# Will this change to a Trainium2 kernel pass its check?

The kernel runs 3 model parts in a row (cnx2, whispe, mpt1b) on the 8 cores of one Trainium2 chip. It is written with Tile and Bass and kept as a source tree under src/, which a build step joins into one file. The check builds it, runs it in the instruction-level simulator with the race detector on, and compares the outputs with a reference. The source before the change passes.

## The change

~~~diff
--- a/src/common/exchange.py
+++ b/src/common/exchange.py
@@ -5,12 +5,12 @@
     def slot(self):
         self.next += 1
         return self.cc.sems[self.next - 1]
-    def _send(self, dst, src, **how):
+    def _send(self, dst, src, alone=False, **how):
         sem = self.slot()
         inc = self.cc.remote_dma_broadcast_einops(dst, src, remote_sem=sem, **how)
-        self.cc.wait_inc(sem, inc, acquire=[dst])
-    def gather(self, dst, src, pattern, sizes=None):
-        self._send(dst, src, repeat=pattern, sizes=sizes)
+        self.cc.wait_inc(sem, inc, acquire=[dst], block_collective=alone)
+    def gather(self, dst, src, pattern, sizes=None, alone=False):
+        self._send(dst, src, alone, repeat=pattern, sizes=sizes)
     def scatter(self, dst, src, pattern, sizes=None):
         self._send(dst, src, rearrange=pattern, sizes=sizes)
 
--- a/src/schedule.py
+++ b/src/schedule.py
@@ -29,18 +29,19 @@
     st.issue("load.window", load1.window(g))
     st.issue("load.vectors1", load1.vectors(g), queue=nc.scalar)
     consts.identities(nc, t)
+    st.issue("load.vectors2", load2.vectors(g) + load2.bias_rows(g), queue=nc.scalar)
     st.issue("load.up1", load1.up_weights(g))
     g.K, g.V = load3.cache(g, "K"), load3.cache(g, "V")
+    g.wo2, g.mlp2, g.w3 = load2.out_weights(g), load2.mlp(g), load3.weights(g)
     st.issue("load.K0", g.K[:3])
 def layer_1(g):
     t, b, st = g.t, g.banks, g.stream
     conv(g)
     norm(g)
-    st.issue("load.small", load2.vectors(g) + load2.bias_rows(g), queue=g.nc.scalar)
+    columns(g, "2", t["rows2"], config2.N_COLS, b[7], t["cols2"])
     for c in range(3):
         flip(g, c, (b[3 + c % 2 * 2], b[4 + c % 2 * 2]))
-    warm(g, 5, b[7], t["wup1a"])
-    columns(g, "2", t["rows2"], config2.N_COLS, b[7], t["cols2"])
+    warm(g, 4, b[7], t["wup1a"])
     st.issue("load.down1", load1.down_weights(g) + g.K[3:5] + load1.residual(g) + load2.qkv_weights(g) + g.K[5:7], after=[t["h1b"]])
     consts.selections(g.nc, t)
     fold(g)
@@ -48,85 +49,84 @@
     sizes(g)
     flip(g, 3, (b[3], b[4]))
     flip(g, 4, (b[5], b[6]))
+    st.issue("load.K7", g.K[7:] + g.wo2[:1], after=[t["allp1"]])
     scale(g)
     act_table(g, ACT.Exp)
     for c in range(3):
         down(g, c)
         send(g, c)
     down(g, 3)
-    flip(g, 5, (b[4], b[5]))
-    flip(g, 6, (b[2], b[3]))
-    wo = load2.out_weights(g)
-    st.issue("load.o2a", g.K[7:] + wo[:1], after=[t["yr12"]])
-    g.late = wo[1:]
+    st.issue("load.o2", g.wo2[1:] + g.mlp2[:1], after=[t["yr12"]])
     merge(g, False)
 def enter_whispe(g):
     t, b, st = g.t, g.banks, g.stream
     pair_norm(g, "_2", b[6][:], t["z2"], b[6], config2.EPS, keep=t["y0"])
     to_channels(g, "whispe.enter", t["z2"], b[3:5], (t["hs2a"], t["hs2b"]), (t["cols2"], config2.COL_GA), config2.COL_BA)
     for c in "ab":
-        g.ex.gather(t["h2" + c][:], t["hs2" + c][:], "R p k c -> S p k R c")
+        g.ex.gather(t["h2" + c][:], t["hs2" + c][:], "R p k c -> S p k R c", alone=(c == "b"))
     for h in range(2):
         g.ex.gather(t["yA"][:, h, :], t["y0"][64 * h:64 * h + 16, :], "R i c -> S (R i) c")
     send(g, 3)
-    flip(g, 7, (b[5], b[6]))
-    warm(g, 10, b[7], t["wdn1"])
-    st.issue("load.mlp2", g.late + load2.mlp(g) + load3.vectors(g) + load3.weights(g)[:1], after=[t["h2b"]])
+    for c in range(5, 8):
+        flip(g, c, (b[3 + c % 2 * 2], b[4 + c % 2 * 2]))
+    warm(g, 6, b[7], t["wdn1"])
+    st.issue("load.mlp2", g.mlp2[1:] + load3.vectors(g) + g.w3[:1], after=[t["h2b"]])
     qkv(g)
-    merge(g, True)
-    g.root.collect("y0", t["y0"], 4)
-    g.root.collect("y0B", t["y0B"], 4)
 def first_rows(g):
     t, b, st = g.t, g.banks, g.stream
     scores, soft, weigh, value = ((lambda q, f=f: f(g, q)) for f in (attend.scores, attend.soft, attend.weigh, attend.value))
     scores(0), soft(0), scores(1), weigh(0), soft(1), scores(2), value(0)
-    st.issue("load.w3", load3.weights(g)[1:] + g.V[:2], after=[t["rmixA"]])
-    for q in range(1, 4):
-        soft(q + 1), scores(q + 2), weigh(q)
-        if q > 1:
-            value(q - 1)
+    st.issue("load.w3", g.w3[1:] + g.V[:2], after=[t["rmixA"]])
+    soft(2), scores(3), weigh(1)
+    for q in (2, 3, 4):
+        soft(q + 1), scores(q + 2), value(q - 1), weigh(q)
     oproj(g, True, b[0])
-    for q in range(4, 7):
+    for q in (5, 6):
         soft(q + 1)
-        if q < 6:
-            scores(q + 2)
-        weigh(q), value(q - 1)
+        if q == 5:
+            scores(7)
+        value(q - 1), weigh(q)
     act_table(g, ACT.Gelu_apprx_tanh)
     pair_norm(g, "_A", b[0][:], t["zA"], b[0], config2.EPS, keep=t["x2A"])
-    weigh(7), value(6)
+    value(6), weigh(7)
     to_channels(g, "whispe.chanA", t["zA"], b[0:2], (t["hAa"], t["hAb"]), (t["cols2"], config2.COL_GM), config2.COL_BM)
     value(7)
     mlp_first.up_down(g, b[0], b[1:3])
+    merge(g, True)
     columns(g, "3", t["rows3"], 16, b[3], t["cols3"])
     qkv3.slope_bias(g)
     clear_weights(g)
-    oproj(g, False, b[4])
     mlp_first.owned(g, b[0])
     st.issue("load.V", g.V[2:] + load3.out_weights(g), after=[t["rsA"]])
+    oproj(g, False, b[4])
     pair_norm(g, "_B", b[4][:], t["zB"], b[4], config2.EPS, keep=t["x2B"])
     to_channels(g, "whispe.chanB", t["zB"], b[5:7], (t["hsBa"], t["hsBb"]), (t["cols2"], config2.COL_GM), config2.COL_BM)
     for c in "ab":
         g.ex.gather(t["hm" + c][:], t["hsB" + c][:], "R p k c -> S p R k c")
+    g.root.collect("y0", t["y0"], 4)
+    g.root.collect("y0B", t["y0B"], 4)
     mlp_first.total(g)
 def next_token(g):
     t, b = g.t, g.banks
     pair_norm(g, "_3", t["y1A"][:], t["z3"], t["y1A"], config3.EPS)
+    act_table(g, ACT.Exp)
     qkv3.channels(g, b[1:3])
     qkv3.qkv(g, b[0], b[3])
+    scores(g, b[1], b[2])
+    mix(g, b[0], b[3], b[6])
+    act_table(g, ACT.Gelu_apprx_tanh)
     mlp.up(g, 0, b[4])
-    scores(g, b[1], b[2])
     mlp.up(g, 1, b[5])
-    mix(g, b[0], b[3], b[6])
+    out3.residual(g, b[1:3])
+    out3.project(g, b[0])
     mlp.up(g, 2, b[4])
     mlp.up(g, 3, b[5])
-    out3.residual(g, b[1:3])
-    out3.project(g, b[0])
     g.root.store("y0", g.outs[0])
     g.root.store("y0B", g.outs[0])
+    out3.finish(g)
     mlp.down(g, 0, b[3:5])
     mlp.down(g, 1, b[5:7])
     mlp.down(g, 2, b[3:5])
-    out3.finish(g)
     mlp.down(g, 3, b[5:7])
     for c in range(2):
         mlp.total(g, c, b[c])
~~~

## Review

The change adds a blocking flag to a gather's wait and moves loads, warm-up calls, merges, root collects and projections in src/schedule.py. The file list of src/ is needed first: which files hold the memory plan, the stream and the exchange?

~~~text
$ wc -l src/*
    1 src/NAME
  206 src/build.py
    7 src/cnx2/config.py
   47 src/cnx2/conv.py
   21 src/cnx2/down.py
    7 src/cnx2/fold.py
   36 src/cnx2/grn.py
   22 src/cnx2/load.py
   20 src/cnx2/merge.py
   38 src/cnx2/norm.py
   20 src/cnx2/plan.py
   23 src/cnx2/up.py
   34 src/common/arena.py
   48 src/common/consts.py
   15 src/common/exchange.py
   29 src/common/norm.py
   35 src/common/order.py
   34 src/common/root.py
   22 src/common/stream.py
   31 src/common/transpose.py
    6 src/common/warm.py
   38 src/main.py
   15 src/mpt1b/cache.py
    6 src/mpt1b/config.py
   20 src/mpt1b/load.py
   34 src/mpt1b/mix.py
   31 src/mpt1b/out.py
   18 src/mpt1b/plan.py
   47 src/mpt1b/qkv.py
   28 src/mpt1b/scores.py
  136 src/schedule.py
   56 src/whispe/attend.py
   10 src/whispe/config.py
   22 src/whispe/load.py
   48 src/whispe/mlp.py
   41 src/whispe/mlp_first.py
   19 src/whispe/oproj.py
   27 src/whispe/plan.py
   25 src/whispe/qkv.py
 1323 total
~~~

The listing names src/common/arena.py, stream.py, exchange.py, order.py, root.py and plan.py files under cnx2, whispe and mpt1b. Next is src/schedule.py as it stands before the change: in what order do loads, merges, gathers and flips run?

~~~text
$ cat -n src/schedule.py | sed -n '1,80p'
1	from src.cnx2 import load as load1
2	from src.cnx2.conv import conv
3	from src.cnx2.down import down, send
4	from src.cnx2.fold import fold
5	from src.cnx2.grn import scale, sizes
6	from src.cnx2.merge import merge
7	from src.cnx2.norm import norm
8	from src.cnx2.up import up
9	from src.common import consts
10	from src.common.consts import ACT
11	from src.common.norm import pair_norm
12	from src.common.transpose import columns, to_channels
13	from src.common.warm import warm
14	from src.mpt1b import config as config3, load as load3, out as out3, qkv as qkv3
15	from src.mpt1b.cache import flip
16	from src.mpt1b.mix import clear_weights, mix
17	from src.mpt1b.scores import scores
18	from src.whispe import attend, config as config2, load as load2, mlp, mlp_first
19	from src.whispe.oproj import oproj
20	from src.whispe.qkv import qkv
21	def run(g):
22	    begin(g)
23	    layer_1(g)
24	    enter_whispe(g)
25	    first_rows(g)
26	    next_token(g)
27	def begin(g):
28	    nc, t, st = g.nc, g.t, g.stream
29	    st.issue("load.window", load1.window(g))
30	    st.issue("load.vectors1", load1.vectors(g), queue=nc.scalar)
31	    consts.identities(nc, t)
32	    st.issue("load.up1", load1.up_weights(g))
33	    g.K, g.V = load3.cache(g, "K"), load3.cache(g, "V")
34	    st.issue("load.K0", g.K[:3])
35	def layer_1(g):
36	    t, b, st = g.t, g.banks, g.stream
37	    conv(g)
38	    norm(g)
39	    st.issue("load.small", load2.vectors(g) + load2.bias_rows(g), queue=g.nc.scalar)
40	    for c in range(3):
41	        flip(g, c, (b[3 + c % 2 * 2], b[4 + c % 2 * 2]))
42	    warm(g, 5, b[7], t["wup1a"])
43	    columns(g, "2", t["rows2"], config2.N_COLS, b[7], t["cols2"])
44	    st.issue("load.down1", load1.down_weights(g) + g.K[3:5] + load1.residual(g) + load2.qkv_weights(g) + g.K[5:7], after=[t["h1b"]])
45	    consts.selections(g.nc, t)
46	    fold(g)
47	    up(g)
48	    sizes(g)
49	    flip(g, 3, (b[3], b[4]))
50	    flip(g, 4, (b[5], b[6]))
51	    scale(g)
52	    act_table(g, ACT.Exp)
53	    for c in range(3):
54	        down(g, c)
55	        send(g, c)
56	    down(g, 3)
57	    flip(g, 5, (b[4], b[5]))
58	    flip(g, 6, (b[2], b[3]))
59	    wo = load2.out_weights(g)
60	    st.issue("load.o2a", g.K[7:] + wo[:1], after=[t["yr12"]])
61	    g.late = wo[1:]
62	    merge(g, False)
63	def enter_whispe(g):
64	    t, b, st = g.t, g.banks, g.stream
65	    pair_norm(g, "_2", b[6][:], t["z2"], b[6], config2.EPS, keep=t["y0"])
66	    to_channels(g, "whispe.enter", t["z2"], b[3:5], (t["hs2a"], t["hs2b"]), (t["cols2"], config2.COL_GA), config2.COL_BA)
67	    for c in "ab":
68	        g.ex.gather(t["h2" + c][:], t["hs2" + c][:], "R p k c -> S p k R c")
69	    for h in range(2):
70	        g.ex.gather(t["yA"][:, h, :], t["y0"][64 * h:64 * h + 16, :], "R i c -> S (R i) c")
71	    send(g, 3)
72	    flip(g, 7, (b[5], b[6]))
73	    warm(g, 10, b[7], t["wdn1"])
74	    st.issue("load.mlp2", g.late + load2.mlp(g) + load3.vectors(g) + load3.weights(g)[:1], after=[t["h2b"]])
75	    qkv(g)
76	    merge(g, True)
77	    g.root.collect("y0", t["y0"], 4)
78	    g.root.collect("y0B", t["y0B"], 4)
79	def first_rows(g):
80	    t, b, st = g.t, g.banks, g.stream
~~~

The file list shows src/common/stream.py with 22 lines. This search prints every line of it: on which queue does st.issue put a load, and what does the after argument wait for?

~~~text
$ grep -rnE . src/common/stream.py
1:class Stream:
2:    DEPTH = 40
3:    def __init__(self, tc):
4:        self.tc, self.nc = tc, tc.nc
5:        self.ring = [tc.alloc_semaphore(f"load{i}") for i in range(self.DEPTH)]
6:        self.gate, self.next = tc.alloc_semaphore("gate"), 0
7:    def _slot(self):
8:        self.next += 1
9:        return self.ring[(self.next - 1) % self.DEPTH]
10:    def issue(self, name, loads, after=(), queue=None):
11:        queue, table = queue or self.nc.sync, {}
12:        assert len(loads) <= self.DEPTH
13:        with self.tc.tile_critical(name=name, done=table):
14:            if after:
15:                queue.keepalive_nop([queue.lower_ap(t[:]) for t in after])
16:                queue.nop().then_inc(self.gate, 1)
17:                table[(self.gate, 1)] = [t[:] for t in after]
18:            for tensor, parts in loads:
19:                slot = self._slot()
20:                for out, src in parts:
21:                    queue.dma_start(out=out, in_=src).then_inc(slot, 16)
22:                table[(slot, 16 * len(parts))] = [tensor[:]]
~~~

The stream gives each load one of 40 ring semaphores and all gated loads share one gate semaphore. Which offsets do the tiles of the plan under src/whispe have?

~~~text
$ grep -rnE . src/whispe/plan.py
1:from src.common.consts import BF, F32
2:from src.common.norm import stats_plan
3:PLAN = {
4:    "wqkv2": ("wb", 0, [128, 3, 8, 128], BF), "wo2a": ("wb", 6144, [128, 4, 1024], BF), "wo2b": ("wb", 14336, [128, 4, 1024], BF),
5:    "wup2": ("wb", 22528, [128, 8, 512], BF), "wdn2": ("wb", 30720, [128, 4, 1024], BF),
6:    "yp2a": ("wb", 6144, [128, 2, 1024], BF), "yp2b": ("wb", 10240, [128, 2, 1024], BF),
7:    "yr2a": ("wb", 14336, [128, 2, 1024], BF), "yr2b": ("wb", 18432, [128, 2, 1024], BF),
8:    "h2a": ("h1", 0, [128, 4, 8, 64], BF), "h2b": ("h1", 4096, [128, 4, 8, 64], BF),
9:    "hma": ("h1", 0, [128, 8, 4, 64], BF), "hmb": ("h1", 4096, [128, 8, 4, 64], BF),
10:    "yA": ("h1", 8192, [128, 2, 512], BF), "rmixA": ("h1", 10240, [128, 8, 64], BF), "rmix": ("h1", 11264, [128, 8, 64], BF),
11:    "rypAa": ("hd", 4096, [128, 256], BF), "rypAb": ("hd", 4608, [128, 256], BF), "rsA": ("hd", 5120, [128, 512], BF),
12:    "hid2": ("d", 8192, [128, 4, 512], BF),
13:    "rows2": ("s1", 12288, [48, 128], BF),
14:    "z2": ("s2", 2048, [128, 512], BF), "zA": ("s2", 3072, [128, 512], BF), "zB": ("s2", 2048, [128, 512], BF),
15:    "hs2a": ("s2", 4096, [128, 4, 64], BF), "hs2b": ("s2", 4608, [128, 4, 64], BF),
16:    "qT": ("s2", 5120, [128, 512], BF), "kT": ("s2", 6144, [128, 512], BF), "v2": ("s2", 7168, [128, 4, 128], BF),
17:    "P0": ("s2", 8192, [128, 512], BF), "P1": ("s2", 9216, [128, 512], BF),
18:    "PT0": ("s2", 10240, [128, 4, 128], BF), "PT1": ("s2", 11264, [128, 4, 128], BF),
19:    "mixA": ("s2", 12288, [128, 64], BF), "mixT": ("s2", 12416, [128, 8, 4, 16], BF), "x2A": ("s2", 13440, [128, 512], F32),
20:    "hAa": ("s2", 15488, [128, 4, 64], BF), "hAb": ("s2", 16000, [128, 4, 64], BF), "hidA": ("s2", 16512, [128, 4, 64], BF),
21:    "ypAa": ("s2", 17024, [128, 256], BF), "ypAb": ("s2", 17536, [128, 256], BF), "sA": ("s2", 17024, [16, 512], BF), "y1A": ("s2", 18048, [128, 512], BF),
22:    "x2B": ("s2", 19072, [128, 512], F32), "hsBa": ("s2", 21120, [128, 4, 64], BF), "hsBb": ("s2", 21632, [128, 4, 64], BF),
23:    "y10": ("s2", 22144, [128, 512], BF), "y11": ("s2", 2048, [128, 512], BF),
24:    **{n: (*where, F32) for n, where in stats_plan(("_2", "_A", "_3", "_B"), "s2", 23168).items()},
25:    **{n: ("s2", 23680 + 32 * i, [128, 1], F32) for i, n in enumerate(("mx0", "mx1", "sm0", "sm1"))},
26:}
27:ARRIVALS = ("h2a", "h2b", "hma", "hmb", "yA", "rmixA", "rmix", "rypAa", "rypAb", "rsA", "yr2a", "yr2b")
~~~

In src/whispe/plan.py wo2a lies at 6144 and wo2b at 14336 of region wb, wup2 at 22528, wdn2 at 30720, and rows2 at 12288 of s1. Which tiles of src/cnx2/plan.py lie on those bytes in wb and s1?

~~~text
$ grep -rnE . src/cnx2/plan.py
1:from src.cnx2.config import CHUNKS
2:from src.common.consts import BF, F32
3:PLAN = {
4:    "wup1a": ("wa", 0, [128, 4, 512], BF), "wup1b": ("wa", 4096, [128, 4, 512], BF), "wdn1": ("wa", 8192, [128, 4, 1024], BF),
5:    "xw": ("hd", 0, [124, 1024], BF), "hid1a": ("hd", 2048, [128, 4, 384], BF), "hid1b": ("hd", 5120, [128, 4, 384], BF),
6:    "diag": ("d", 0, [128, 56, 128], BF),
7:    **{f"{n}1{c}": (region, 2048 * tiles[0], [128, len(tiles), 1024], BF) for n, region in (("yp", "d"), ("yr", "yr")) for c, tiles in enumerate(CHUNKS)},
8:    "h1a": ("h1", 0, [128, 8, 4, 96], BF), "h1b": ("h1", 6144, [128, 8, 4, 96], BF),
9:    "xT0": ("s1", 0, [128, 4, 102], BF), "xT1": ("s1", 832, [128, 4, 102], BF), "z1": ("s1", 1664, [96, 1024], BF),
10:    "hs1a": ("s1", 3712, [128, 4, 96], BF), "hs1b": ("s1", 4480, [128, 4, 96], BF),
11:    "xr1": ("s1", 5248, [96, 1024], BF), "ls1": ("s1", 7296, [128, 1024], BF),
12:    "rows1": ("s1", 9344, [72, 128], BF), "move": ("s1", 9600, [124, 102], BF), "move32": ("s1", 11040, [124, 102], F32),
13:    "junk1": ("s1", 9856, [128, 384], BF),
14:    "st1": ("s1", 10624, [96, 2, 6], F32), "mv1": ("s1", 10688, [96, 2], F32), "rs1": ("s1", 10720, [96, 1], F32),
15:    "nm1": ("s1", 10752, [96, 1], F32), "sq1": ("s1", 10784, [128, 8], F32), "size1": ("s1", 10816, [128, 4], F32),
16:    "part1": ("s1", 10848, [128, 1], F32), "allp1": ("s1", 10880, [128, 8], F32), "tot1": ("s1", 10912, [128, 4], F32),
17:    "inv1": ("s1", 10944, [128, 1], F32), "sc1": ("s1", 10976, [128, 4], F32), "gs1": ("s1", 11008, [128, 4], F32),
18:    "y0": ("s2", 0, [128, 512], BF), "y0B": ("s2", 1024, [64, 512], BF),
19:}
20:ARRIVALS = ("h1a", "h1b", "allp1", "yr10", "yr11", "yr12", "yr13")
~~~

In src/cnx2/plan.py the region wb holds no tile, move32 ends below 12288 of s1, y0 and y0B begin s2, and diag fills region d. Where do the tiles of src/mpt1b/plan.py lie, in particular those that share ks, kt, wa, wb and s1?

~~~text
$ grep -rnE . src/mpt1b/plan.py
1:from src.common.consts import BF, F32
2:from src.mpt1b.config import CHUNKS, PER
3:PLAN = {
4:    **{f"K{c}": ("ks", 4096 * c, [128, PER, 2, 128], BF) for c in range(CHUNKS)},
5:    **{f"V{c}": ("ks", 4096 * c, [128, PER, 2, 128], BF) for c in range(CHUNKS)},
6:    **{f"KT{c}": ("kt", 4096 * c, [128, PER, 2, 2, 64], BF) for c in range(CHUNKS)},
7:    "wq3": ("wa", 0, [128, 16, 256], BF), "wk3": ("wa", 8192, [128, 16, 256], BF), "wv3": ("d", 0, [128, 16, 256], BF),
8:    "wo3": ("yr", 0, [128, 16, 2, 128], BF),
9:    "rmix3": ("h1", 8192, [128, 8, 128], BF), "ry2": ("hd", 0, [128, 8, 128], F32),
10:    "z3": ("s1", 0, [128, 512], BF),
11:    "h3la": ("s1", 1024, [128, 4, 64], BF), "h3lb": ("s1", 1536, [128, 4, 64], BF), "h3ha": ("s1", 2048, [128, 4, 64], BF), "h3hb": ("s1", 2560, [128, 4, 64], BF),
12:    "qT3": ("s1", 3072, [128, 128], BF), "prod3": ("s1", 3328, [128, 128], F32), "vT3": ("s1", 3840, [128, 128], F32),
13:    "S3": ("s1", 4352, [128, 128], F32), "T3": ("s1", 4864, [128, 129], F32), "P3": ("s1", 5408, [128, 128], BF),
14:    "D3": ("s1", 5920, [128, 128], BF), "mix3": ("s1", 6176, [128, 128], BF), "pT3": ("s1", 11584, [128, 2, 64, 2], BF),
15:    "o3": ("s1", 6432, [128, 128], F32), "y1r": ("s1", 6944, [128, 1024], BF), "y2": ("s1", 8992, [128, 1024], BF),
16:    "rows3": ("s1", 11264, [16, 128], BF), "mx3": ("s1", 11520, [128, 1], F32), "sm3": ("s1", 11552, [128, 1], F32),
17:}
18:ARRIVALS = ("rmix3", "ry2")
~~~

In src/mpt1b/plan.py K and V share ks, wv3 shares d with diag and the yp1 tiles, wo3 shares yr with the yr1 tiles, and rmix3 shares h1 8192 with yA. Banks and y0B around the late merge are open hazards. Which banks and tiles does src/cnx2/merge.py use?

~~~text
$ grep -rnE . src/cnx2/merge.py
1:from src.cnx2.config import CHUNKS
2:def merge(g, rest):
3:    t, L, nc, b = g.t, g.lanes, g.nc, g.banks
4:    pe, act, dve, pool = L.all
5:    rows, at, chunks, bank = (32, 64, (3,), b[7]) if rest else (64, 0, (0, 1, 2), b[6])
6:    with L.section("cnx2.merge" + "B" * rest) as done:
7:        half = [(bank[rows * h:rows * h + rows, :], slice(512 * h, 512 * h + 512)) for h in range(2)]
8:        for out, cols in half:
9:            nc.tensor.matmul(out, t["ident"][:96, at:at + rows], t["xr1"][:, cols], start=True, stop=False)
10:        for out, cols in half:
11:            nc.tensor.matmul(out, t["pick"][:, 0, :rows], t["brows"][:, cols], start=False, stop=False)
12:        for c in chunks:
13:            for n, tile in enumerate(CHUNKS[c]):
14:                for out, cols in half:
15:                    mm = nc.tensor.matmul(out, t["sel"][:, tile, :rows], t[f"yr1{c}"][:, n, cols], start=False, stop=(tile in (3, 5)))
16:        m = pe.mark(mm)
17:        done(m, bank, t["ident"], t["xr1"], t["pick"], t["brows"], t["sel"], *(t[f"yr1{c}"] for c in chunks))
18:        if rest:
19:            act.wait(m)
20:            done(act.mark(nc.scalar.copy(t["y0B"][:], bank[:64, :])), bank, t["y0B"])
~~~

merge with rest true uses bank 7, reads xr1, brows, sel, pick, ident and yr13, and writes y0B. The bias rows are now loaded much earlier. Where does src/whispe/load.py put the vectors, bias rows and weights, and in how many loads?

~~~text
$ grep -rnE . src/whispe/load.py
1:from src.whispe.config import ROW_DOWN, ROW_O, ROW_UP, VECTORS
2:def vectors(g):
3:    t, ins, at, parts = g.t, g.ins, 0, []
4:    for name, n in VECTORS:
5:        parts.append((t["rows2"][at:at + n, :], ins[name][:].rearrange("(k c) -> k c", c=128)))
6:        at += n
7:    return [(t["rows2"], parts)]
8:def bias_rows(g):
9:    b, row = g.t["brows"], lambda n: g.ins[n][:].rearrange("(a c) -> a c", a=1)
10:    return [(b, [(b[0:1, :], row("cnx2_b_down0")), (b[32 * ROW_O:32 * ROW_O + 1, :], row("whispe_b_o")),
11:                 (b[32 * ROW_DOWN:32 * ROW_DOWN + 1, :], row("whispe_b_down")), (b[32 * ROW_UP:32 * ROW_UP + 1, :512], row("whispe_b_up"))])]
12:def qkv_weights(g):
13:    t, ins = g.t, g.ins
14:    return [(t["wqkv2"], [(t["wqkv2"][:, i, :, :], by_tile(ins[f"whispe_w_{n}"])) for i, n in enumerate("qkv")])]
15:def out_weights(g):
16:    t, src = g.t, by_tile(g.ins["whispe_w_o"])
17:    return [(t[n], [(t[n][:, k, :], src[:, at + k, :]) for k in range(4)]) for n, at in (("wo2a", 0), ("wo2b", 4))]
18:def mlp(g):
19:    t, up, down = g.t, by_tile(g.ins["whispe_w_up"]), by_tile(g.ins["whispe_w_down"])
20:    return [(t["wup2"], [(t["wup2"][:, k:k + 2, :], up[:, k:k + 2, :]) for k in range(0, 8, 2)]), (t["wdn2"], [(t["wdn2"][:, k, :], down[:, k, :]) for k in range(4)])]
21:def by_tile(w):
22:    return w[:, :].rearrange("(k p) n -> p k n", p=128)
~~~

Where do brows, sel, pick and the column tiles lie in src/common/consts.py, and what writes that memory, such as a clear of the same bytes before or after the load?

~~~text
$ grep -rnE . src/common/consts.py
1:import numpy as np
2:from concourse import mybir
3:from concourse.masks import make_identity
4:BF = mybir.dt.bfloat16
5:F32 = mybir.dt.float32
6:ALU = mybir.AluOpType
7:ACT = mybir.ActivationFunctionType
8:AX = mybir.AxisListType
9:PLAN = {
10:    "ident": ("const", 0, [128, 128], BF), "ident32": ("const", 256, [128, 128], F32), "ones": ("const", 768, [128, 128], BF),
11:    "mean4096": ("const", 1024, [128, 128], F32), "pick": ("const", 1536, [128, 4, 64], BF),
12:    "sel": ("const", 2560, [128, 6, 64], BF), "eps": ("const", 3328, [128, 2], F32),     "selrow": ("const", 3392, [128, 2, 128], BF), "ones32": ("const", 3904, [128, 1], F32), "row32": ("const", 6656, [1, 128], F32),
13:    "halves": ("const", 7200, [128, 2, 16], BF), "mod16": ("const", 7296, [128, 16], F32), "eps8": ("const", 7360, [1, 8], F32),
14:    "cols1": ("const", 3936, [128, 72], F32), "cols2": ("const", 4224, [128, 48], F32), "cols3": ("const", 4416, [128, 16], F32),
15:    "bias3": ("const", 4480, [128, 2], F32), "dist3": ("const", 4512, [128, 1], F32), "slope3": ("const", 4544, [128, 2], BF),
16:    "brows": ("const", 4576, [128, 1024], BF), "power": ("const", 6624, [128, 2], F32),
17:}
18:def window_table():
19:    r, i, j = np.arange(8)[:, None, None], np.arange(124)[None, :, None], np.arange(102)[None, None, :]
20:    return (92 * r + i == 96 * r - 3 + j).astype(np.float32)
21:def identities(nc, t):
22:    make_identity(nc, t["ident"][:])
23:    nc.vector.memset(t["ones"][:], 1.0)
24:    nc.vector.memset(t["power"][:, 0:1], -0.5)
25:    nc.vector.memset(t["power"][:, 1:2], 0.5)
26:    nc.vector.memset(t["brows"][:], 0.0)
27:def selections(nc, t):
28:    v, ident, sel, selrow = nc.vector, t["ident"], t["sel"], t["selrow"]
29:    v.memset(t["mean4096"][:], 1.0 / 4096)
30:    v.memset(t["row32"][:], 1.0)
31:    v.memset(t["eps8"][:], 0.0)
32:    v.memset(t["eps8"][:, 0:1], 1e-6)
33:    v.memset(t["pick"][:], 0.0)
34:    for r in range(4):
35:        v.memset(t["pick"][32 * r:32 * r + 1, r, :], 1.0)
36:    v.memset(t["halves"][:], 0.0)
37:    for h in range(2):
38:        v.memset(t["halves"][64:65, h, 8 * h:8 * h + 8], 1.0)
39:    v.memset(sel[:], 0.0)
40:    v.reduce_sum(t["mod16"][:], ident[:].rearrange("p (g i) -> p i g", i=16), axis=AX.X)
(48 lines in all)
~~~

brows lies at 4576 in const, is cleared in identities, which stays ahead of the moved load, and sel and pick are set in selections ahead of fold. Which banks and tiles does src/whispe/oproj.py use in each of its two forms?

~~~text
$ grep -rnE . src/whispe/oproj.py
1:from src.whispe.config import ROW_O
2:def oproj(g, first, bank):
3:    t, L, nc = g.t, g.lanes, g.nc
4:    pe, act, dve, pool = L.all
5:    mix, res = (t["rmixA"], t["yA"]) if first else (t["rmix"], t["y0"])
6:    with L.section(f"whispe.oproj{'A' if first else 'B'}") as done:
7:        for h in range(2):
8:            out, cols = bank[64 * h:64 * h + 64, :], slice(512 * h, 512 * h + 512)
9:            nc.tensor.matmul(out, t["pick"][:, ROW_O, :], t["brows"][:, cols], start=True, stop=False)
10:        if first:
11:            for h in range(2):
12:                nc.tensor.matmul(bank[64 * h:64 * h + 64, :], t["ident"][:, :64], res[:, h, :], start=False, stop=False)
13:        else:
14:            nc.tensor.matmul(bank[:], t["ident"][:], res[:], start=False, stop=False)
15:        for k in range(8):
16:            for h in range(2):
17:                m = nc.tensor.matmul(bank[64 * h:64 * h + 64, :], mix[:, k, :], t["wo2" + "ab"[k // 4]][:, k % 4, 512 * h:512 * h + 512], start=False, stop=(k == 7))
18:        m = pe.mark(m)
19:        done(m, mix, res, t["wo2a"], t["wo2b"], t["ident"], t["pick"], t["brows"], bank)
~~~

oproj B now runs after mlp_first.owned instead of before it. Which banks, tiles, gathers and staging buffers do up_down and owned in src/whispe/mlp_first.py use, and can they collide with merge in bank 7 or oproj in bank 4?

~~~text
$ grep -rnE . src/whispe/mlp_first.py
1:from src.common.consts import ACT, ALU
2:from src.whispe.config import ROW_UP, tile_of
3:def up_down(g, b_up, downs):
4:    t, L, nc = g.t, g.lanes, g.nc
5:    pe, act, dve, pool = L.all
6:    with L.section("whispe.mlpA") as done:
7:        for m in range(4):
8:            out, cols = b_up[:, 64 * m:64 * m + 64], slice(128 * m, 128 * m + 128)
9:            nc.tensor.matmul(out, t["brows"][:, cols], t["pick"][:, ROW_UP, :], start=True, stop=False)
10:            for kk in range(8):
11:                mm = nc.tensor.matmul(out, t["wup2"][:, tile_of(kk), cols], t["hA" + "ab"[kk // 4]][:, kk % 4, :], start=False, stop=(kk == 7))
12:        act.wait(pe.mark(mm))
13:        pe.wait(act.mark(nc.scalar.activation(t["hidA"][:].rearrange("p m q -> p (m q)"), b_up[:, :256], ACT.Gelu_apprx_tanh)))
14:        for c, (lane, copy) in enumerate(((dve, nc.vector.tensor_copy), (act, nc.scalar.copy))):
15:            for m in range(4):
16:                for h in range(2):
17:                    at = 512 * h + 256 * c
18:                    mm = nc.tensor.matmul(downs[c][64 * h:64 * h + 64, :256], t["hidA"][:, m, :], t["wdn2"][:, m, at:at + 256], start=(m == 0), stop=(m == 3))
19:            lane.wait(pe.mark(mm))
20:            done(lane.mark(copy(t["ypA" + "ab"[c]][:], downs[c][:, :256])), t["ypA" + "ab"[c]], downs[c])
21:        done((act, act.n), t["hidA"], b_up)
22:        done((pe, pe.n), t["brows"], t["pick"], t["wup2"], t["hAa"], t["hAb"], t["hidA"], t["wdn2"], b_up, *downs)
23:    for c in "ab":
24:        g.ex.scatter(t["rypA" + c][:], t["ypA" + c][:], "R (h S i) c -> S (R h i) c", sizes={"h": 2, "i": 8})
25:def owned(g, bank):
26:    t, L, nc = g.t, g.lanes, g.nc
27:    pe, act, dve, pool = L.all
28:    with L.section("whispe.ownedA") as done:
29:        for h in range(2):
30:            nc.tensor.matmul(bank[:16, :], t["halves"][:, h, :], t["brows"][:, 512 * h:512 * h + 512], start=(h == 0), stop=False)
31:        for c in range(2):
32:            m = nc.tensor.matmul(bank[:16, 256 * c:256 * c + 256], t["sel"][:, 0, :16], t["rypA" + "ab"[c]][:], start=False, stop=(c == 1))
33:        m = pe.mark(m)
34:        done(m, t["halves"], t["brows"], t["sel"], t["rypAa"], t["rypAb"], bank)
35:        dve.wait(m)
36:        done(dve.mark(nc.vector.tensor_copy(t["sA"][:], bank[:16, :])), t["sA"], bank)
37:    g.ex.gather(t["rsA"][:], t["sA"][:], "R (h i) c -> S (h R i) c", sizes={"h": 2})
38:def total(g):
39:    t, L, nc = g.t, g.lanes, g.nc
40:    with L.section("whispe.totalA") as done:
(41 lines in all)
~~~

oproj and mlp_first use the banks passed in, banks 0, 1, 2 and 4; oproj B reads y0 but not y0B. Next is src/whispe/mlp.py: which banks, hidden tiles and partial tiles do up and down hold?

~~~text
$ grep -rnE '^' src/whispe/mlp.py
1:from src.common.consts import ACT, ALU
2:from src.whispe.config import COL_UP, ROW_DOWN, tile_of
3:def up(g, m, bank):
4:    t, L, nc = g.t, g.lanes, g.nc
5:    pe, act, dve, pool = L.all
6:    with L.section(f"whispe.up{m}") as done:
7:        for kk in range(8):
8:            mm = nc.tensor.matmul(bank[:], t["wup2"][:, tile_of(kk), 128 * m:128 * m + 128], t["hm" + "ab"[kk // 4]][:, :, kk % 4, :], start=(kk == 0), stop=(kk == 7))
9:        mm = pe.mark(mm)
10:        done(mm, t["wup2"], t["hma"], t["hmb"], bank)
11:        act.wait(mm)
12:        out, src = t["hid2"][:, m, :].rearrange("p (m r i) -> p r m i", r=8, i=16), bank[:].rearrange("p (r m i) -> p r m i", r=8, i=16)
13:        done(act.mark(nc.scalar.activation(out, src, ACT.Gelu_apprx_tanh, bias=t["cols2"][:, COL_UP + m:COL_UP + m + 1])), t["hid2"], t["cols2"], bank)
14:def down(g, tile, banks):
15:    t, L, nc = g.t, g.lanes, g.nc
16:    pe, act, dve, pool = L.all
17:    c, n = "ab"[tile // 2], tile % 2
18:    yp = t["yp2" + c]
19:    with L.section(f"whispe.down{tile}") as done:
20:        for h, bank in enumerate(banks):
21:            for m in range(4):
22:                mm = nc.tensor.matmul(bank[:], t["hid2"][:, m, tile * 128:(tile + 1) * 128], t["wdn2"][:, m, h * 512:(h + 1) * 512], start=(m == 0), stop=(m == 3))
23:            lane, copy = ((dve, nc.vector.tensor_copy), (act, nc.scalar.copy))[h]
24:            mm = pe.mark(mm)
25:            done(mm, bank)
26:            lane.wait(mm)
27:            done(lane.mark(copy(yp[:, n, h * 512:(h + 1) * 512], bank[:])), bank, yp)
28:        done(mm, t["hid2"], t["wdn2"])
29:    if n:
30:        g.ex.scatter(t["yr2" + c][:], yp[:], "R (S i) t c -> S (R i) t c", sizes={"i": 16})
31:def total(g, c, bank):
32:    t, L, nc = g.t, g.lanes, g.nc
33:    pe, act, dve, pool = L.all
34:    rows, arrived = slice(32 * c, 32 * c + 32), t["yr2" + "ab"[c]]
35:    with L.section(f"whispe.total{c}") as done:
36:        parts = [(slice(64 * h + 32 * c, 64 * h + 32 * c + 32), slice(512 * h, 512 * h + 512)) for h in range(2)]
37:        for at, cols in parts:
38:            nc.tensor.matmul(bank[at, :], t["pick"][:, ROW_DOWN, :32], t["brows"][:, cols], start=True, stop=False)
39:        for k in range(2):
40:            for at, cols in parts:
(48 lines in all)
~~~

up and down use the banks passed in, 3 to 6. columns, cache.flip and scores stay unread.

## Verdict

1. The change makes the wait for h2b blocking, issues loads earlier or in new groups, and moves merge(True), oproj B, collects, flips and mix.
2. Blocking wait: src/schedule.py lines 67 to 71 issue both h2 gathers before yA and send(3); in the diff the wait follows its own send on each core.
3. brows: the memset in consts.py line 26 precedes the moved load.
4. merge(True) reads xr1 and yr13, uses bank 7 and writes y0B; it precedes load.V (wo3 over yr).
5. Weightiest risk: peers' hmb lands on h2b while the SP gate of load.mlp2 reads it. Before, wo2b followed that gate. Now wdn2 does; mlpA needs wdn2 before rypA is sent, and each peer's owned waits for rypA on PE ahead of oproj B and hm. This is ordered.
6. yr2 over wo2b: peers need hm, sent after oproj B. rmix3 over yA: peers need rsA, sent after oproj A.
7. Open, weighed low: the unread bodies of columns, flip and scores.

Forecast: passes.

## The check

~~~text
tile_stack_cnx2_whispe_mpt1b.py: 37 modules, 1155 lines
Relative error of output 0 in the simulator: 2.859e-03
Relative error of output 1 in the simulator: 4.534e-03
Relative error of output 2 in the simulator: 5.804e-03
1 passed
~~~

## What the pass rests on

The check passed with output errors below 6e-3. The weightiest order found was hmb from peers landing on h2b behind the SP gate of load.mlp2. Where does lib/concourse name keepalive_nop and RaceCondition?

~~~text
$ grep -rnE 'keepalive_nop|class RaceCondition|keepalive' lib/concourse
(library or docs, not printed)
~~~

The search did not show whether the nop counts as a read; it pointed to lib/concourse/race_detector.pyi line 41 and tile.py line 898. What does the race detector's stub say about which accesses it compares?

~~~text
$ cat -n lib/concourse/race_detector.pyi | sed -n '1,60p'
(library or docs, not printed)
~~~

The stub of keepalive_nop lies at lib/concourse/bass_primitives_rust.pyi line 177. What does it say about whether the access patterns passed are treated as reads by the simulator?

~~~text
$ cat -n lib/concourse/bass_primitives_rust.pyi | sed -n '172,200p'
(library or docs, not printed)
~~~

Neither stub shows whether the nop on h2b is a tracked read. The order of merge before the collect of y0B is simpler to isolate, provided the displaced merge meets no wo3 bytes. Which tiles does the last chunk of src/cnx2/config.py hold?

~~~text
$ cat -n src/cnx2/config.py | sed -n '1,7p'
1	EPS_NORM = 1e-6
2	EPS_GRN = 1e-6
3	TAPS = 7
4	OWN = 96
5	WINDOW = OWN + 6
6	CHUNKS = ((0, 1), (2,), (3,), (4, 5))
7	COL_TAPS, COL_GAIN, COL_BIAS = 0, 56, 64
~~~

Chunk 3 holds tiles 4 and 5, so yr13 starts at 2048 times 4, which is 8192 of yr, where the 16*2*128*2 = 8192 bytes of wo3 end. The patch inverts the order of merge and the y0B collect. Does the check then see a read of unwritten y0B?

The change moves merge(g, True) and the collect of y0B both to later places in first_rows, and the pair stays safe because merge still comes first in program order. With the collect ahead of merge, program order gives Tile a write after a read in place of a read after a write, so the transfers take bytes of y0B that nothing has written.

~~~diff
--- a/src/schedule.py
+++ b/src/schedule.py
@@ -92,6 +92,7 @@
     to_channels(g, "whispe.chanA", t["zA"], b[0:2], (t["hAa"], t["hAb"]), (t["cols2"], config2.COL_GM), config2.COL_BM)
     value(7)
     mlp_first.up_down(g, b[0], b[1:3])
+    g.root.collect("y0B", t["y0B"], 4)
     merge(g, True)
     columns(g, "3", t["rows3"], 16, b[3], t["cols3"])
     qkv3.slope_bias(g)
@@ -104,7 +105,6 @@
     for c in "ab":
         g.ex.gather(t["hm" + c][:], t["hsB" + c][:], "R p k c -> S p R k c")
     g.root.collect("y0", t["y0"], 4)
-    g.root.collect("y0B", t["y0B"], 4)
     mlp_first.total(g)
 def next_token(g):
     t, b = g.t, g.banks
~~~

A bad read is likely: the build should succeed, and the simulator should stop with an uninitialized read of y0B in s2 by the local dma_start of rank 0 or by a remote_dma of another core, before any output is compared.

~~~text
tile_stack_cnx2_whispe_mpt1b.py: 37 modules, 1155 lines
E   concourse.bass_interp.WorkerFailure: Worker process crashed during simulation: 1 (exit code 1), 2 (exit code 1), 3 (exit code 1), 4 (exit code 1), 5 (exit code 1), 6 (exit code 1), 7 (exit code 1), 8 (exit code 1)
E   Worker 1 raised RuntimeError: Attempt to read data for sbuf tensor timed_kernel/y0B_156 (id: 69) accessed memory that's uninitialized [len(self.mem_ids) = 183]
E   caused by RuntimeError: in instruction I-1770: OpDebugInfo(OpDebugInfoData { op_name: None, tensorizer_id: None, filename: Some("tile_stack_cnx2_whispe_mpt1b.py"), lineno: Some(163), bass_funcname: Some("common_root__Root.collect"), kernel_name: Some("test_tile_stack_cnx2_whispe_mpt1b:timed_kernel"), 
E   (The other workers' errors are in this exception's `raised`, and on stderr.)
1 failed
~~~

## Why

The change passes with merge(g, True) and the collect of y0B both moved from enter_whispe into first_rows, merge still first. In src/cnx2/merge.py line 20 the act lane's copy fills y0B, the tile that the collect is given to send. The last patch put that collect directly ahead of merge, and so also ahead of the collect of y0 and the hm gathers. All 8 workers crashed, and worker 1, core 0, raised an uninitialized read of y0B in Root.collect. That bears out this one order. The runs do not isolate the others, such as the blocking wait on h2b, the earlier loads or owned ahead of oproj B. In these runs, the collect of y0B held where merge's copy into y0B came earlier in program order, and failed where that copy came later.

Read before the verdict: src/schedule.py:1-80.
